# Will this change to a Trainium2 kernel pass its check?

The kernel runs 3 model parts in a row (switch, bloom560, glmedge) on the 8 cores of one Trainium2 chip. It is written with Tile and Bass and kept as a source tree under src/, which a build step joins into one file. The check builds it, runs it in the instruction-level simulator with the race detector on, and compares the outputs with a reference. The source before the change passes.

## The change

~~~diff
--- a/src/bloom560/mlp.py
+++ b/src/bloom560/mlp.py
@@ -2,6 +2,7 @@
 from src.bloom560.outproj import HALVES
 from src.common.columns import turned
 from src.common.kernel import ACTF
+from src.common.order import finished
 BANKS = ((None, 2, 7, 3), (4, 5, 6, 3))
 def up(k, side, ready=None):
     nc, a, pe, act, s = k.nc, k.a, k.pe, k.act, k.nc.scalar
@@ -49,11 +50,13 @@
     return done
 def round_partial(k, half, tick):
     k.pe.wait(k.nc.vector, tick)
-    return k.dve(k.nc.vector.tensor_copy((k.a.pp_0, k.a.pp_1)[half][:], k.a.bank((2, 7)[half])))
+    k.dve(k.nc.vector.tensor_copy((k.a.pp_0, k.a.pp_1)[half][:], k.a.bank((2, 7)[half])), by=2)
+    finished(k, k.dve, f"pp_{half}", before=1)
 def round_own(k, half, tick):
     lo, hi = HALVES[half]
     k.pe.wait(k.nc.vector, tick)
-    return k.dve(k.nc.vector.tensor_copy((k.a.y1b_0, k.a.y1b_1)[half][:], k.a.ps[:, lo:hi]))
+    k.dve(k.nc.vector.tensor_copy((k.a.y1b_0, k.a.y1b_1)[half][:], k.a.ps[:, lo:hi]), by=2)
+    finished(k, k.dve, f"y1b_{half}", before=1)
 def add_partial(k, half):
     lo, hi = HALVES[half]
     return k.pe(k.nc.tensor.matmul(k.a.ps[:, lo:hi], k.a.ident[:], (k.a.pr_0, k.a.pr_1)[half][:], start=False, stop=True, skip_group_check=True))
--- a/src/bloom560/sections.py
+++ b/src/bloom560/sections.py
@@ -42,7 +42,9 @@
         load.load_up(k, (3,))
         load.load_row_biases(k)
         load.load_down(k, range(4))
+        glm_load.load_gate(k, range(EARLIER))
         attention.attention(k)
+EARLIER = 3
 def project(k):
     nc = k.nc
     with section(
@@ -53,12 +55,10 @@
     ):
         touch(k, pe="wo2 wu2_0 wu2_1 wu2_2 wu2_3 wd2_0 wd2_1", act="hid2", dve="z3 h3t x3r")
         rest(k, "mix2")
-        glm_load.load_gate_up(k)
+        glm_load.load_gate(k, range(EARLIER, 8))
         outproj.begin(k)
         warm(k, 2, 4)
         ticks = outproj.project(k)
-        k.pe.wait(nc.sync, ticks[-1])
-        glm_load.load_down(k)
         ready = outproj.norm(k, ticks)
         finished(k, k.act, "h3t")
         finished(k, k.dve, "h3t")
@@ -73,10 +73,13 @@
     nc, v = k.nc, k.nc.vector
     with section(
         k, "bloom_neighbour",
-        pe="ps h3p hid2 hr2 wu2_0 wu2_1 wu2_2 wu2_3 wd2_0 wd2_1 wd2_2 wd2_3 part2 sum3",
+        pe="ps h3p hid2 hr2 wu2_0 wu2_1 wu2_2 wu2_3 wd2_0 wd2_1 wd2_2 wd2_3",
         act="colv w3u",
-        dve="ps colv w3g part2 x3r hid2",
+        dve="ps colv w3g",
     ):
+        rest(k, "h3t")
+        glm_load.load_up(k)
+        glm_load.load_down(k)
         gate, up = glm_mlp.Fold(k, k.a.w3g), glm_mlp.Fold(k, k.a.w3u)
         gate.multiply(on_dve=True)
         gate.add()
@@ -88,8 +91,8 @@
         finished(k, k.dve, "pq3")
         up.multiply(range(2))
         glm_front.add_kept(k, sums)
+        finished(k, k.dve, "part2", "x3r", "hid2", "hr2")
         mlp.round_partial(k, 0, mlp.down(k, 1, 0, range(4, FT), stop=True))
-        finished(k, k.dve, "pp_0")
         mlp.down(k, 1, 1, range(8), start=True)
 def rows(k):
     with section(
@@ -103,7 +106,7 @@
         finished(k, k.dve, "z4")
         up.multiply(range(2, 8))
         mlp.round_partial(k, 1, mlp.down(k, 1, 1, range(8, FT), stop=True))
-        finished(k, k.dve, "pp_1", "ps")
+        finished(k, k.dve, "ps")
         up.add(range(2), done=2)
         mlp.down(k, 0, 0, range(EARLY, FT))
 def feed(k):
@@ -114,7 +117,7 @@
     ):
         rest(k, "z4")
         mlp.round_own(k, 0, mlp.add_partial(k, 0))
-        finished(k, k.dve, "y1b_0", "ps")
+        finished(k, k.dve, "ps")
         glm_mlp.Fold(k, k.a.w3u).add(range(2, 8), done=8)
         mlp.down(k, 0, 1, range(10))
 
--- a/src/common/order.py
+++ b/src/common/order.py
@@ -13,8 +13,8 @@
             self.seen[engine] = tick
     def reset(self):
         self.n, self.seen = 0, {}
-def finished(k, counter, *names):
-    k.early.setdefault((counter.sem, counter.n), []).extend(getattr(k.a, x)[:] for x in names)
+def finished(k, counter, *names, before=0):
+    k.early.setdefault((counter.sem, counter.n - before), []).extend(getattr(k.a, x)[:] for x in names)
 @contextmanager
 def section(k, name, **uses):
     counters = dict(pe=k.pe, act=k.act, dve=k.dve, pool=k.pool)
--- a/src/common/warm.py
+++ b/src/common/warm.py
@@ -8,7 +8,7 @@
     for name in pe.split():
         nc.tensor.matmul(k.a.bank(bank)[0:1, 0:1], column(name), k.a.zeros[:, 0:1], start=True, stop=True)
     for names, eng, c, row in ((act, nc.scalar, k.act, 0), (dve, nc.vector, k.dve, 32)):
-        cells = [column(name) for name in names.split()] + [k.a.bank(spare)[row : row + 1, 0:1]]
+        cells = [column(name) for name in names.split()] + ([] if spare is None else [k.a.bank(spare)[row : row + 1, 0:1]])
         for cell in cells:
             rows = slice(0, 128) if cell.shape[0] == 128 else slice(row, row + 1)
             last = eng.activation(cell, k.a.zeros[rows, 0:1], ACTF.Copy) if eng is nc.scalar else eng.memset(cell, 0.0)
--- a/src/glmedge/front.py
+++ b/src/glmedge/front.py
@@ -1,5 +1,7 @@
 from src.common.kernel import ACTF, ALU
 from src.common.norm import mean_square
+from src.common.order import finished
+from src.common.warm import touch
 from src.bloom560.outproj import HALVES
 from src.glmedge.config import EPS, R
 def constants(k):
@@ -29,6 +31,7 @@
     for half, (c, tick) in enumerate(copied):
         c.wait(nc.tensor, tick)
         ticks.append(pe(nc.tensor.matmul(a.bank((6, 3)[half])[0:64, :], a.sum3[:], a.part2[:, 512 * half : 512 * half + 512], start=True, stop=True)))
+    finished(k, pe, "part2", "sum3")
     for half, (eng, c, copy) in enumerate(engines[::-1]):
         pe.wait(eng, ticks[half])
         c(copy(a.pq3[32:64, 512 * half : 512 * half + 512], a.bank((6, 3)[half])[32:64, :]))
@@ -40,6 +43,7 @@
         k.dve(v.tensor_tensor(a.x3r[0:32, lo:hi], a.bank((6, 3)[half])[0:32, :], a.x3r[0:32, lo:hi], op=ALU.add))
 def normalize(k):
     nc, a, v, s, dve, act = k.nc, k.a, k.nc.vector, k.nc.scalar, k.dve, k.act
+    touch(k, act="gate3 r3", dve="y1r z4", spare=None)
     for i, (lo, hi) in enumerate(HALVES):
         dve.wait(s, dve(v.tensor_tensor(a.y1r[0:32, lo:hi], a.x3r[0:32, lo:hi], a.prq3[0:32, lo:hi], op=ALU.add)))
         squared = act(mean_square(nc, s, a.gate3[0:32, 0:512], a.y1r[0:32, lo:hi], R, a.r3[0:32, i : i + 1]))
--- a/src/glmedge/load.py
+++ b/src/glmedge/load.py
@@ -1,10 +1,12 @@
-def load_gate_up(k):
-    st, a = k.stream, k.a
-    for name, tile in (("gate", a.w3g), ("up", a.w3u)):
-        w = k.ins[f"glmedge_w_{name}"][:, :].rearrange("(h p k) f -> h p k f", h=2, p=128)
-        for h in range(2):
-            for k0 in range(0, 8, 2):
-                st.load(tile, tile[:, h, k0 : k0 + 2, :], w[h, :, k0 : k0 + 2, :])
+def load_pieces(k, name, tile, pieces):
+    w = k.ins[f"glmedge_w_{name}"][:, :].rearrange("(h p k) f -> h p k f", h=2, p=128)
+    for i in pieces:
+        h, rows = i // 4, slice(2 * (i % 4), 2 * (i % 4) + 2)
+        k.stream.load(tile, tile[:, h, rows, :], w[h, :, rows, :])
+def load_gate(k, pieces):
+    load_pieces(k, "gate", k.a.w3g, pieces)
+def load_up(k):
+    load_pieces(k, "up", k.a.w3u, range(8))
 def load_down(k):
     w = k.ins["glmedge_w_down"][:, :].rearrange("(p k) f -> p k f", p=128)
     for i in range(6):
--- a/src/glmedge/mlp.py
+++ b/src/glmedge/mlp.py
@@ -59,8 +59,8 @@
             last = nc.tensor.matmul(out, a.hid3[:, m, :], a.wd3[:, m, cols], start=m == 0, stop=m == FT - 1)
         eng, c, copy = (nc.scalar, k.act, nc.scalar.copy) if n % 2 else (nc.vector, k.dve, nc.vector.tensor_copy)
         pe.wait(eng, pe(last))
-        c(copy(getattr(a, f"part3_{n}")[:], out))
-        finished(k, c, f"part3_{n}")
+        c(copy(getattr(a, f"part3_{n}")[:], out), by=2)
+        finished(k, c, f"part3_{n}", before=1)
 def rows(n):
     return slice(32 * (n // 2), 32 * (n // 2) + 16)
 def pieces(k):
@@ -75,6 +75,6 @@
     tick = k.pe(nc.tensor.matmul(total(k, n), a.same16[:], getattr(a, f"parts3_{n}")[:], start=False, stop=True))
     eng, c, copy = (nc.scalar, k.act, nc.scalar.copy) if n % 2 else (nc.vector, k.dve, nc.vector.tensor_copy)
     k.pe.wait(eng, tick)
-    c(copy(getattr(a, f"y2_{n}")[rows(n), :], total(k, n)))
-    finished(k, c, f"y2_{n}")
+    c(copy(getattr(a, f"y2_{n}")[rows(n), :], total(k, n)), by=2)
+    finished(k, c, f"y2_{n}", before=1)
 
--- a/src/glmedge/sections.py
+++ b/src/glmedge/sections.py
@@ -14,7 +14,6 @@
         bloom_mlp.down(k, 0, 1, range(10, FT))
         bloom_mlp.round_own(k, 1, bloom_mlp.add_partial(k, 1))
         finished(k, k.pe, "hid2", "pr_1", "wd2_2", "wd2_3")
-        finished(k, k.dve, "y1b_1")
         mlp.down(k, mlp.gate_up(k, turned))
 def finish(k):
     with section(k, "glm_sum", pe="ps same16 parts3_0 parts3_1 parts3_2 parts3_3 parts3_4 pick3 y1b_0 y1b_1", act="ps", dve="ps"):
--- a/src/schedule.py
+++ b/src/schedule.py
@@ -32,8 +32,8 @@
             to.swap([(a.prq3[0:32, :], a.pq3[32:64, :])])
             to.swap([(a.pr_0[:], a.pp_0[:])])
             bloom.rows(k)
+            to.gather(a.x4n[:], a.z4[1:32:2, :], repeat="R j f -> S (R j) f")
             to.swap([(a.pr_1[:], a.pp_1[:])])
-            to.gather(a.x4n[:], a.z4[1:32:2, :], repeat="R j f -> S (R j) f")
             bloom.feed(k)
             to.move(y1.moves(0))
         on_rank0(k, y0.store)
~~~

## Review

The diff gives finished a before argument and uses by=2 on several counters. This look at src/common/order.py, where finished and section are defined, asks how the early entries recorded by finished are turned into releases.

~~~text
$ cat -n src/common/order.py | sed -n '1,80p'
1	from contextlib import contextmanager
2	class Counter:
3	    def __init__(self, tc, name, engine):
4	        self.sem, self.engine, self.n = tc.alloc_semaphore(name), engine, 0
5	        self.seen = {}
6	    def __call__(self, ins, by=1):
7	        ins.then_inc(self.sem, by)
8	        self.n += by
9	        return self.n
10	    def wait(self, engine, tick):
11	        if tick > self.seen.get(engine, 0):
12	            engine.wait_ge(self.sem, tick)
13	            self.seen[engine] = tick
14	    def reset(self):
15	        self.n, self.seen = 0, {}
16	def finished(k, counter, *names):
17	    k.early.setdefault((counter.sem, counter.n), []).extend(getattr(k.a, x)[:] for x in names)
18	@contextmanager
19	def section(k, name, **uses):
20	    counters = dict(pe=k.pe, act=k.act, dve=k.dve, pool=k.pool)
21	    for c in counters.values():
22	        c.reset()
23	    k.stream.reset()
24	    k.early, done = {}, {}
25	    with k.tc.tile_critical(name=name, done=done):
26	        yield
27	        for which, names in uses.items():
28	            c = counters[which]
29	            assert c.n, (name, which)
30	            done.setdefault((c.sem, c.n), []).extend(getattr(k.a, x)[:] for x in names.split())
31	        for key, tensors in (*k.early.items(), *k.stream.done.items()):
32	            done.setdefault(key, []).extend(tensors)
~~~

Lines 27 to 32 show that finished entries and stream.done become keys of a semaphore and a count in the done dictionary given to tile_critical; rest is not in this file. This look from that call asks where the library defines tile_critical.

~~~text
$ grep -rnE 'tile_critical|\bdone\b|critical_done' lib/concourse
(library or docs, not printed)
~~~

This look at src/common/stream.py, from the k.stream.done name at line 31 of src/common/order.py, asks how the stream issues loads, how many semaphores or queues it rotates, and which counts it declares done.

~~~text
$ cat -n src/common/stream.py | sed -n '1,50p'
1	RING = 12
2	class Stream:
3	    def __init__(self, tc):
4	        self.queue = tc.nc.sync
5	        self.ring = [tc.alloc_semaphore(f"load{i}") for i in range(RING)]
6	        self.next, self.counts, self.done = 0, [0] * RING, {}
7	    def reset(self):
8	        self.counts, self.done = [0] * RING, {}
9	    def load(self, tensor, out, in_):
10	        i = self.next
11	        self.next = (i + 1) % RING
12	        sem = self.ring[i]
13	        if self.counts[i]:
14	            self.queue.wait_ge(sem, self.counts[i])
15	        self.queue.dma_start(out=out, in_=in_).then_inc(sem, 16)
16	        self.counts[i] += 16
17	        self.done.setdefault((sem, self.counts[i]), []).append(tensor[:])
18	        return sem, self.counts[i]
19	def bunch(k, loads):
20	    for _, out, in_ in loads:
21	        k.nc.scalar.dma_start(out=out, in_=in_).then_inc(k.bunch, 16)
22	    ticket = k.bunch, 16 * len(loads)
23	    k.stream.done.setdefault(ticket, []).extend(tensor[:] for tensor, _, _ in loads)
24	    return ticket
25	def landed(engine, *tickets):
26	    for sem, count in tickets:
27	        engine.wait_ge(sem, count)
28	def rest(k, name):
29	    k.stream.load(getattr(k.a, name), k.a.first_column(name)[64:65, :], k.ins["bloom560_b_o"][0:1].unsqueeze(0))
~~~

The grep pointed to tile_critical at lib/concourse/tile_rust.pyi lines 849 to 854; src/common/stream.py lines 1 to 18 showed twelve rotating semaphores on the sync queue, with a wait before each reuse within a section. This look asks what done= releases at an intermediate count, and what guards the body's accesses.

~~~text
$ cat -n lib/concourse/tile_rust.pyi | sed -n '846,925p'
(library or docs, not printed)
~~~

This look at src/bloom560/sections.py, whose sections the diff edits, asks which loads, rests and touches stand in each section, and which tiles the moved gate, up and down loads share a section with.

~~~text
$ cat -n src/bloom560/sections.py | sed -n '1,80p'
1	from src.bloom560 import attention, front, load, mlp, outproj, prepare
2	from src.bloom560.config import FT
3	from src.common.kernel import ACTF
4	from src.common.norm import LN_EXP
5	from src.common.order import finished, section
6	from src.common.stream import rest
7	from src.common.warm import touch, warm
8	from src.glmedge import front as glm_front
9	from src.glmedge import load as glm_load
10	from src.glmedge import mlp as glm_mlp
11	from src.switch import combine
12	def begin(k):
13	    with section(
14	        k, "bloom_norm",
15	        pe="ps comb back_in ident z2 zeros vrows vquads wraw2 ba2 wext2 bx2",
16	        act="ps zeros y0b mv2 z2t",
17	        dve="ps y0b st2 mv2 z2 cols bias2",
18	    ):
19	        touch(k, pe="comb", act="z2t", dve="y0b z2")
20	        k.act.wait(k.nc.scalar, k.act(k.nc.scalar.activation(k.a.y0b[:, 767:768], k.a.zeros[:, 0:1], ACTF.Copy)))
21	        rest(k, "back")
22	        load.load_up(k, (2,))
23	        warm(k, 4, 4)
24	        ticks = combine.combine(k)
25	        summed = prepare.bias_sums(k)
26	        front.norm(k, *ticks)
27	        finished(k, k.dve, "z2t")
28	        prepare.biases(k, summed)
29	def attend(k):
30	    with section(
31	        k, "bloom_attention",
32	        pe="ps ident wqkv2 zall2_0 zall2_1 zall2_2 zall2_3 vt2 qa2 qb2 k2 p2 pt2 v2 nat2 zeros",
33	        act="ps zeros bias2 qa2 vt2 v2 s2 negm2 p2 pt2 mix2",
34	        dve="ps bias2 qa2 qb2 k2 v2 alibi2 negm2 s2 pt2 rec2 nat2 mix2",
35	        pool="pick3 sum3",
36	    ):
37	        glm_front.constants(k)
38	        touch(k, pe="wqkv2", act="qa2 vt2 v2 p2", dve="k2 qb2 s2 mix2")
39	        prepare.pad(k)
40	        warm(k, 3, 4)
41	        rest(k, "z2t")
42	        load.load_up(k, (3,))
43	        load.load_row_biases(k)
44	        load.load_down(k, range(4))
45	        attention.attention(k)
46	def project(k):
47	    nc = k.nc
48	    with section(
49	        k, "bloom_outproj",
50	        pe="ps zeros ones brow2 ident y0b got2 wo2 z3 hid2 wu2_0 wu2_1 wu2_2 wu2_3 wd2_0 wd2_1",
51	        act="ps zeros mv2 shift2 z3 colv hid2 cols",
52	        dve="ps st2 mv2 shift2 z3 colv x3r",
53	    ):
54	        touch(k, pe="wo2 wu2_0 wu2_1 wu2_2 wu2_3 wd2_0 wd2_1", act="hid2", dve="z3 h3t x3r")
55	        rest(k, "mix2")
56	        glm_load.load_gate_up(k)
57	        outproj.begin(k)
58	        warm(k, 2, 4)
59	        ticks = outproj.project(k)
60	        k.pe.wait(nc.sync, ticks[-1])
61	        glm_load.load_down(k)
62	        ready = outproj.norm(k, ticks)
63	        finished(k, k.act, "h3t")
64	        finished(k, k.dve, "h3t")
65	        for lo, _ in outproj.HALVES:
66	            biased = outproj.row_bias(k, 1, lo)
67	        kept = glm_front.keep_rows(k, k.pe(biased))
68	        gelu = mlp.up(k, 0, ready)
69	        k.dve.wait(nc.tensor, kept)
70	        mlp.down(k, 0, 0, range(EARLY), gelu)
71	EARLY = 6
72	def neighbour(k):
73	    nc, v = k.nc, k.nc.vector
74	    with section(
75	        k, "bloom_neighbour",
76	        pe="ps h3p hid2 hr2 wu2_0 wu2_1 wu2_2 wu2_3 wd2_0 wd2_1 wd2_2 wd2_3 part2 sum3",
77	        act="colv w3u",
78	        dve="ps colv w3g part2 x3r hid2",
79	    ):
80	        gate, up = glm_mlp.Fold(k, k.a.w3g), glm_mlp.Fold(k, k.a.w3u)
~~~

Which tiles share memory is not yet shown. This look at src/glmedge/mlp.py, which the diff edits at the by=2 counts, asks how the Fold class reads the gate and up tiles, which waits it takes, and how the dve and act counts are formed.

~~~text
$ cat -n src/glmedge/mlp.py | sed -n '1,80p'
1	from src.common.arena import BF
2	from src.common.columns import eight
3	from src.common.kernel import ACTF, ALU
4	from src.common.order import finished
5	from src.glmedge.config import FT, KT, PIECES
6	BANKS = (2, 7, 3, 4, 5)
7	class Fold:
8	    def __init__(self, k, w):
9	        self.k, self.w, self.ticks = k, w, {}
10	    def multiply(self, tiles=range(KT), on_dve=False):
11	        k, s, v, w = self.k, self.k.nc.scalar, self.k.nc.vector, self.w
12	        for t in tiles:
13	            x, g = w[:, 0, t, :], eight(k.a, "glmedge_g_m", t)
14	            self.ticks[t] = (k.dve, k.dve(v.tensor_scalar_mul(x, x, g))) if on_dve else (k.act, k.act(s.activation(x, x, ACTF.Copy, scale=g)))
15	    def add(self, tiles=range(KT), done=0):
16	        k, v, w = self.k, self.k.nc.vector, self.w
17	        for t in tiles:
18	            if t >= done:
19	                counter, tick = self.ticks[t]
20	                counter.wait(v, tick)
21	            last = v.scalar_tensor_tensor(w[:, 0, t, :], w[:, 1, t, :], eight(k.a, "glmedge_g_m", t, 1), w[:, 0, t, :], op0=ALU.mult, op1=ALU.add)
22	        k.dve(last)
23	def turn(k):
24	    nc, a, act = k.nc, k.a, k.act
25	    ticks = []
26	    for half, bank in enumerate((5, 6)):
27	        out = a.bank(bank, dtype=BF)[:, 0:512]
28	        for t in range(4):
29	            last = nc.tensor.transpose(out[:, 128 * t : 128 * t + 128], a.x4n[:, 4 * half + t :: KT], a.ident[:])
30	        k.pe.wait(nc.scalar, k.pe(last))
31	        ticks.append(act(nc.scalar.copy(a.x4[:, 4 * half : 4 * half + 4, :], out.rearrange("p (k r) -> p k r", k=4))))
32	    return ticks
33	def gate_up(k, turned):
34	    nc, a, pe, v, s, dve, act = k.nc, k.a, k.pe, k.nc.vector, k.nc.scalar, k.dve, k.act
35	    hid = a.hid3[:].rearrange("p m t -> p (m t)")
36	    ticks = []
37	    for i, w in enumerate((a.w3g, a.w3u)):
38	        for first, n in ((0, 4), (4, 2)):
39	            for m in range(first, first + n):
40	                out = a.bank(3 + 2 * i + first // 4)[:, 128 * (m % 4) : 128 * (m % 4) + 128]
41	                for t in range(KT):
42	                    act.wait(nc.tensor, turned[i or t // 4])
43	                    last = nc.tensor.matmul(out, w[:, 0, t, m::FT], a.x4[:, t, :], start=t == 0, stop=t == KT - 1)
44	            tick = pe(last)
45	            pe.wait(v if i else s, tick)
46	            lo, hi = 128 * first, 128 * (first + n)
47	            if i == 0:
48	                gate = act(s.activation(a.gate3[:, lo:hi], a.bank(3 + first // 4)[:, 0 : hi - lo], ACTF.Silu))
49	            else:
50	                act.wait(v, gate)
51	                ticks.append(dve(v.tensor_tensor(hid[:, lo:hi], a.gate3[:, lo:hi], a.bank(5 + first // 4)[:, 0 : hi - lo], op=ALU.mult)))
52	    return ticks
53	def down(k, hid):
54	    nc, a, pe = k.nc, k.a, k.pe
55	    for n, cols in enumerate(PIECES):
56	        out = a.bank(BANKS[n])[:, 0 : cols.stop - cols.start]
57	        for m in range(FT):
58	            k.dve.wait(nc.tensor, hid[m // 4])
59	            last = nc.tensor.matmul(out, a.hid3[:, m, :], a.wd3[:, m, cols], start=m == 0, stop=m == FT - 1)
60	        eng, c, copy = (nc.scalar, k.act, nc.scalar.copy) if n % 2 else (nc.vector, k.dve, nc.vector.tensor_copy)
61	        pe.wait(eng, pe(last))
62	        c(copy(getattr(a, f"part3_{n}")[:], out))
63	        finished(k, c, f"part3_{n}")
64	def rows(n):
65	    return slice(32 * (n // 2), 32 * (n // 2) + 16)
66	def pieces(k):
67	    return [(getattr(k.a, f"y2_{n}")[rows(n), :], cols) for n, cols in enumerate(PIECES)]
68	def total(k, n):
69	    return k.a.bank(n % 2)[rows(n), 0 : PIECES[n].stop - PIECES[n].start]
70	def residual(k, n):
71	    cols, y1b = slice(PIECES[n].start % 1024, (PIECES[n].stop - 1) % 1024 + 1), (k.a.y1b_0, k.a.y1b_1)
72	    k.nc.tensor.matmul(total(k, n), k.a.pick3[0:32, :], y1b[cols.start // 512][0:32, cols.start % 512 : (cols.stop - 1) % 512 + 1], start=True, stop=False)
73	def add_up(k, n):
74	    nc, a = k.nc, k.a
75	    tick = k.pe(nc.tensor.matmul(total(k, n), a.same16[:], getattr(a, f"parts3_{n}")[:], start=False, stop=True))
76	    eng, c, copy = (nc.scalar, k.act, nc.scalar.copy) if n % 2 else (nc.vector, k.dve, nc.vector.tensor_copy)
77	    k.pe.wait(eng, tick)
78	    c(copy(getattr(a, f"y2_{n}")[rows(n), :], total(k, n)))
79	    finished(k, c, f"y2_{n}")
~~~

The library stub gave only the signature, so intermediate releases are unanswered; Fold.multiply (lines 10 to 14) issues activations without any wait on a load, while the diff puts load_up into bloom_neighbour itself. This look asks what stands between the section's start and up.multiply.

~~~text
$ cat -n src/bloom560/sections.py | sed -n '72,125p'
72	def neighbour(k):
73	    nc, v = k.nc, k.nc.vector
74	    with section(
75	        k, "bloom_neighbour",
76	        pe="ps h3p hid2 hr2 wu2_0 wu2_1 wu2_2 wu2_3 wd2_0 wd2_1 wd2_2 wd2_3 part2 sum3",
77	        act="colv w3u",
78	        dve="ps colv w3g part2 x3r hid2",
79	    ):
80	        gate, up = glm_mlp.Fold(k, k.a.w3g), glm_mlp.Fold(k, k.a.w3u)
81	        gate.multiply(on_dve=True)
82	        gate.add()
83	        mlp.pick_rows(k, 0)
84	        gelu = mlp.up(k, 1)
85	        nc.scalar.preload_act_table_set(LN_EXP)
86	        sums = glm_front.sum_rows(k, mlp.rows_down(k, mlp.pick_rows(k, 1, gelu)), lambda: mlp.down(k, 1, 0, range(4), gelu, start=True))
87	        finished(k, k.act, "ps", "hid2", "cols", "part2", "pq3")
88	        finished(k, k.dve, "pq3")
89	        up.multiply(range(2))
90	        glm_front.add_kept(k, sums)
91	        mlp.round_partial(k, 0, mlp.down(k, 1, 0, range(4, FT), stop=True))
92	        finished(k, k.dve, "pp_0")
93	        mlp.down(k, 1, 1, range(8), start=True)
94	def rows(k):
95	    with section(
96	        k, "bloom_rows",
97	        pe="ps hid2 wd2_1 wd2_2 wd2_3",
98	        act="colv w3u r3 gate3 y1r",
99	        dve="colv w3u x3r prq3 y1r r3",
100	    ):
101	        up = glm_mlp.Fold(k, k.a.w3u)
102	        glm_front.normalize(k)
103	        finished(k, k.dve, "z4")
104	        up.multiply(range(2, 8))
105	        mlp.round_partial(k, 1, mlp.down(k, 1, 1, range(8, FT), stop=True))
106	        finished(k, k.dve, "pp_1", "ps")
107	        up.add(range(2), done=2)
108	        mlp.down(k, 0, 0, range(EARLY, FT))
109	def feed(k):
110	    with section(
111	        k, "bloom_mlp",
112	        pe="ps ident hid2 pr_0 wd2_0 wd2_1 wd2_2",
113	        dve="w3u colv",
114	    ):
115	        rest(k, "z4")
116	        mlp.round_own(k, 0, mlp.add_partial(k, 0))
117	        finished(k, k.dve, "y1b_0", "ps")
118	        glm_mlp.Fold(k, k.a.w3u).add(range(2, 8), done=8)
119	        mlp.down(k, 0, 1, range(10))
~~~

The same Fold lines also leave open whether some other place waits on the load ring. This look over the whole of src, following wait_ge and landed from src/common/stream.py, asks for the complete list of raw waits and their engines.

~~~text
$ grep -rnE 'wait_ge|landed|\.ring|stream\.load|load_up|rest\(' src
src/bloom560/sections.py:21:        rest(k, "back")
src/bloom560/sections.py:22:        load.load_up(k, (2,))
src/bloom560/sections.py:41:        rest(k, "z2t")
src/bloom560/sections.py:42:        load.load_up(k, (3,))
src/bloom560/sections.py:55:        rest(k, "mix2")
src/bloom560/sections.py:115:        rest(k, "z4")
src/bloom560/load.py:11:        k.stream.load(k.a.wo2, k.a.wo2[:, 4 * h : 4 * h + 4, :], w[:, 4 * h : 4 * h + 4, :])
src/bloom560/load.py:12:def load_up(k, chunks):
src/bloom560/load.py:16:        k.stream.load(tile, tile[:], w[c, :, :, :])
src/bloom560/load.py:21:        k.stream.load(tile, tile[:], w[c, :, :, :])
src/bloom560/load.py:24:        k.stream.load(k.a.brow2, k.a.brow2[0:1, i, :], k.ins[f"bloom560_{name}"][:].unsqueeze(0))
src/switch/experts.py:53:                nc.tensor.wait_ge(*got[m // 4])
src/switch/sections.py:7:from src.common.stream import landed, rest
src/switch/sections.py:37:        nc.tensor.wait_ge(*got_s)
src/switch/sections.py:50:        columns.load_rest(k)
src/switch/sections.py:83:            nc.vector.wait_ge(*ticket)
src/switch/sections.py:94:        rest(k, "mix1b")
src/switch/sections.py:109:        rows = columns.turn_rest(k, a.bank(7)[:, 420:])
src/switch/sections.py:111:        columns.copy_rest(k, a.bank(7)[:, 420:], rows)
src/switch/sections.py:125:        rest(k, "sent")
src/switch/sections.py:128:        bloom_load.load_up(k, (0, 1))
src/switch/front.py:11:    return dict.fromkeys(range(first, first + n), k.stream.load(k.a.x1all, k.a.x1all[:, first : first + n, :], x[:, i : i + n, :]))
src/switch/front.py:21:        eng.wait_ge(*self.got[i])
src/switch/load.py:13:        k.stream.load(wo1, out, w[head, :, :, :])
src/switch/load.py:15:    k.stream.load(k.a.xo, k.a.xo[:], src(k.ins["switch_x"], k.pid_sp * (32 * D), (256 * D, 4), (D, 32), (1, D)))
src/switch/load.py:20:    return [k.stream.load(tile, tile[:, n * i : n * i + n, :], w[:, n * i : n * i + n, :]) for i in range(3)]
src/switch/qkv.py:12:    return {m: k.stream.load(a.w_raw, a.w_raw[:, m, :, :], ins[f"switch_w_{'qkv'[m]}"][:, :].rearrange("(p k) c -> p k c", p=128)) for m in names}
src/switch/qkv.py:16:        g.wait_ge(*got[m])
src/common/stream.py:5:        self.ring = [tc.alloc_semaphore(f"load{i}") for i in range(RING)]
src/common/stream.py:12:        sem = self.ring[i]
src/common/stream.py:14:            self.queue.wait_ge(sem, self.counts[i])
src/common/stream.py:25:def landed(engine, *tickets):
src/common/stream.py:27:        engine.wait_ge(sem, count)
src/common/stream.py:28:def rest(k, name):
src/common/stream.py:29:    k.stream.load(getattr(k.a, name), k.a.first_column(name)[64:65, :], k.ins["bloom560_b_o"][0:1].unsqueeze(0))
src/common/order.py:12:            engine.wait_ge(self.sem, tick)
src/common/columns.py:11:def load_rest(k):
src/common/columns.py:29:def turn_rest(k, out):
src/common/columns.py:36:def copy_rest(k, out, tick):
src/common/kernel.py:17:        return self.stream.load(self.a.index, self.a.index[0:1, 0:1], self.nc.partition_id_tensor[0:1, 0:1].bitcast(I32))
(42 lines in all)
~~~

The stub did not say how done= releases tiles or whether a body's own accesses are ordered. This look in docs, from the tile_critical name in src/common/order.py line 25, asks which pages state those two rules.

~~~text
$ grep -rnE 'tile_critical|done=' docs
(library or docs, not printed)
~~~

The docs grep pointed to docs/trainium-docs/programming-models/02-tile.md lines 118 to 160, and the src grep, of which 40 of 42 lines are printed, showed waits on a load ticket in the switch files and on the queue itself. This look asks whether done= orders a body's own load before that body's reader.

~~~text
$ cat -n docs/trainium-docs/programming-models/02-tile.md | sed -n '116,175p'
(library or docs, not printed)
~~~

Lines 116 to 169 of 02-tile.md showed that Tile puts no waits between the instructions of one body; the kernel has to order these itself, so w3u stands unordered after the change. This look, following w3g, w3u, wd3 and h3t, asks where they are placed.

~~~text
$ grep -rnE 'w3g|w3u|wd3|h3t|wo2|got2|part2|gate3|wqkv2|alloc_sbuf_tensor_at' src/common
src/common/arena.py:24:                setattr(self, name, nc.alloc_sbuf_tensor_at(name, [128, *free], dtype, offset=base + offset))
~~~

This look over src, following w3u from act="colv w3u" at line 77 of src/bloom560/sections.py, asks which lines name w3u or Fold and whether one of them could carry a wait for its load.

~~~text
$ grep -rnE 'w3u|w3g|wd3|Fold|stream\.done|\.next\b' src
src/bloom560/sections.py:77:        act="colv w3u",
src/bloom560/sections.py:78:        dve="ps colv w3g part2 x3r hid2",
src/bloom560/sections.py:80:        gate, up = glm_mlp.Fold(k, k.a.w3g), glm_mlp.Fold(k, k.a.w3u)
src/bloom560/sections.py:98:        act="colv w3u r3 gate3 y1r",
src/bloom560/sections.py:99:        dve="colv w3u x3r prq3 y1r r3",
src/bloom560/sections.py:101:        up = glm_mlp.Fold(k, k.a.w3u)
src/bloom560/sections.py:113:        dve="w3u colv",
src/bloom560/sections.py:118:        glm_mlp.Fold(k, k.a.w3u).add(range(2, 8), done=8)
src/common/stream.py:6:        self.next, self.counts, self.done = 0, [0] * RING, {}
src/common/stream.py:10:        i = self.next
src/common/stream.py:11:        self.next = (i + 1) % RING
src/common/stream.py:23:    k.stream.done.setdefault(ticket, []).extend(tensor[:] for tensor, _, _ in loads)
src/common/order.py:31:        for key, tensors in (*k.early.items(), *k.stream.done.items()):
src/glmedge/sections.py:8:        pe="ps w3g w3u x4n x4 hid3 wd3 ident",
src/glmedge/mlp.py:7:class Fold:
src/glmedge/mlp.py:37:    for i, w in enumerate((a.w3g, a.w3u)):
src/glmedge/mlp.py:59:            last = nc.tensor.matmul(out, a.hid3[:, m, :], a.wd3[:, m, cols], start=m == 0, stop=m == FT - 1)
src/glmedge/plan.py:4:    **stack(W0 + 16_384, ("w3g", [2, 8, 768], BF), ("w3u", [2, 8, 768], BF), end=WU2),
src/glmedge/plan.py:5:    **stack(WO2, ("wd3", [6, 2048], BF), end=A0),
src/glmedge/load.py:3:    for name, tile in (("gate", a.w3g), ("up", a.w3u)):
src/glmedge/load.py:11:        k.stream.load(k.a.wd3, k.a.wd3[:, i, :], w[:, i, :])
~~~

The last results showed no line naming w3u or Fold that waits for a load ticket, and load_pieces in the diff discards the ticket. The placement stacks at src/glmedge/plan.py lines 4 and 5 were seen without the neighbouring tiles, so the overlap of moved loads stays open. Does the unordered w3u access decide the check?

## Verdict

1. The change moves the w3u loads from bloom_outproj into bloom_neighbour, where up.multiply(range(2)) also stands (sections.py:89).
2. Before, the loads and the multiply stood in different sections. Stream.done listed w3u at its ring counts (stream.py:17, order.py:31), so Tile added the wait at the section's edge.
3. Now both are in one body. 02-tile.md lines 118 and 169 leave that order to the kernel. Stream.load returns a ticket (stream.py:18), and load_pieces drops it. Fold.multiply (glmedge/mlp.py:10-14) reads and overwrites w3u[:, 0, 0:2, :] on nc.scalar without a wait on the ticket that load_pieces drops. The first up piece writes exactly those columns on nc.sync (h=0, rows 0:2). The queue's own wait at stream.py:14 orders nc.sync alone.
4. Gate is still loaded in earlier sections, so the edge into bloom_neighbour covers gate.multiply. wd3 is read in glmedge/mlp.py:59, called from glmedge/sections.py, a later section.
5. by=2 with before=1: the lower value is first passed by the same increment (order.py:6-9).
6. Open: the neighbours of w3g and wd3 in plan.py:4-5 in the attention section, the touches in normalize, the earlier gather against the queues, and the dropped wait on ticks[-1]. These are likely harmless or secondary; step 3 weighs most.

Forecast: data race.

## The check

~~~text
tile_stack_switch_bloom560_glmedge.py: 40 modules, 1927 lines
E   concourse.bass_interp.WorkerRaceCondition: Worker process crashed during simulation: 1 (exit code 1), 2 (exit code 1), 3 (exit code 1), 4 (exit code 1), 5 (exit code 1), 6 (exit code 1), 7 (exit code 1), 8 (exit code 1)
E   Worker 1 raised bass_rust.RaceCondition: Single-core race (core 0)
E   READ(timed_kernel/w3u_231) without proper synchronization with prior op WRITE(timed_kernel/w3u_231) that updates load7 to 96, but this READ only waited on load7 >= 80. The prior op is SDMA packets on HWDGE queue of SP (qSPDynamicHW) engines 0,1,2,3,4,5,6,7,8,9,10,11,12,13,14,15 (#68 on engine 0).
E   Prior Instruction I-3130 :  SP DMACopy wait:S[load7]>=80 out=[dt.bfloat16@timed_kernel/w3u_231_set:[[12288, 128], [1, 1536]]] in=[dt.bfloat16@glmedge_w_up_set:[[6144, 128], [1, 1536]]] queue=qSPDynamicHW mode=Copy oob_is_err=True cce_op=AluOpType.bypass single_packet=False ant_dge_precooked=True  update:S[load7]+=16 layer=timed_kernel
E   Current Instruction I-3382 : ACT Activation out=[dt.bfloat16@timed_kernel/w3u_231_set:[[12288, 128], [1, 768]]] in=[dt.bfloat16@timed_kernel/w3u_231_set:[[12288, 128], [1, 768]], 0, dt.float32@timed_kernel/colv_221_set+38:[[70, 128], [1, 1]], 0] func=ActivationFunctionType.Copy  update:S[act]++1 layer=timed_kernel
E   Prior WRITE AP: PhysicalAccessPattern(ap=[[12288, 128], [1, 1536]], offset=0, dtype=dt.bfloat16, dynamic_ap_info=None, memref='timed_kernel/w3u_231', memsetref='timed_kernel/w3u_231_set', shape_register=None, bass_ap=None)
E   Current READ AP: PhysicalAccessPattern(ap=[[12288, 128], [1, 768]], offset=0, dtype=dt.bfloat16, dynamic_ap_info=None, memref='timed_kernel/w3u_231', memsetref='timed_kernel/w3u_231_set', shape_register=None, bass_ap=None)
E   Shadow view of prior WRITE:1704
E   Shadow view of current READ:1802
E   Prior Instruction Traceback:
E     File "test_sim_stack_switch_bloom560_glmedge.py", line 1161, in test_tile_stack_switch_bloom560_glmedge
E       _rtest()
E     File "test_sim_stack_switch_bloom560_glmedge.py", line 867, in test_tile_stack_switch_bloom560_glmedge
E       _ret = tile_stack_switch_bloom560_glmedge_kernel(tc, ins, outs)
E     File "src/main.py:32, in tile_stack_switch_bloom560_glmedge_kernel
E       schedule__run(k)
E     File "src/schedule.py:31, in schedule__run
E       bloom560_sections__neighbour(k)
E     File "src/bloom560/sections.py:81, in bloom560_sections__neighbour
E       glmedge_load__load_up(k)
E     File "src/glmedge/load.py:9, in glmedge_load__load_up
E       glmedge_load__load_pieces(k, "up", k.a.w3u, range(8))
E     File "src/glmedge/load.py:5, in glmedge_load__load_pieces
E       k.stream.load(tile, tile[:, h, rows, :], w[h, :, rows, :])
E     File "src/common/stream.py:15, in load
E       self.queue.dma_start(out=out, in_=in_).then_inc(sem, 16)
E   Current Instruction Traceback:
E     File "test_sim_stack_switch_bloom560_glmedge.py", line 1161, in test_tile_stack_switch_bloom560_glmedge
E       _rtest()
E     File "test_sim_stack_switch_bloom560_glmedge.py", line 867, in test_tile_stack_switch_bloom560_glmedge
E       _ret = tile_stack_switch_bloom560_glmedge_kernel(tc, ins, outs)
E     File "src/main.py:32, in tile_stack_switch_bloom560_glmedge_kernel
E       schedule__run(k)
E     File "src/schedule.py:31, in schedule__run
E       bloom560_sections__neighbour(k)
E     File "src/bloom560/sections.py:92, in bloom560_sections__neighbour
E       up.multiply(range(2))
E     File "src/glmedge/mlp.py:14, in multiply
E       self.ticks[t] = (k.dve, k.dve(v.tensor_scalar_mul(x, x, g))) if on_dve else (k.act, k.act(s.activation(x, x, common_kernel__ACTF.Copy, scale=g)))
E   caused by RuntimeError: in instruction I-3382: OpDebugInfo(OpDebugInfoData { op_name: None, tensorizer_id: None, filename: Some("tile_stack_switch_bloom560_glmedge.py"), lineno: Some(995), bass_funcname: Some("glmedge_mlp__Fold.multiply"), kernel_name: Some("test_tile_stack_switch_bloom560_glmedge:timed_kernel"), 
E   (The other workers' errors are in this exception's `raised`, and on stderr.)
1 failed
~~~

## Finding the cause

The run answered that the race fires: the ACT activation I-3382 reads w3u while the SP load I-3130 raises load7 to 96. This look, following the stack of w3g, w3u and wd3 in src/glmedge/plan.py, asks which tiles the plan files place at the same bases.

~~~text
$ grep -rnE 'stack\(|^[A-Z0-9_, ]+ = |WO2|WU2|A0' src
src/main.py:8:PAIRS, ALL = ("core_a", "core_b"), ("core_a", "core_b", "hbm")
src/bloom560/config.py:1:D, DIN, F = 1024, 768, 2048
src/bloom560/config.py:2:KT, KIN, FT = D // 128, DIN // 128, F // 128
src/bloom560/config.py:3:EPS = 1e-5
src/bloom560/config.py:4:BIG = 1.0e30
src/bloom560/sections.py:47:EARLIER = 3
src/bloom560/sections.py:71:EARLY = 6
src/bloom560/mlp.py:6:BANKS = ((None, 2, 7, 3), (4, 5, 6, 3))
src/bloom560/plan.py:1:from src.common.arena import A0, BF, F32, W0, WO2, WQ2, WU2, stack
src/bloom560/plan.py:2:PLAN = {
src/bloom560/plan.py:3:    **{f"wu2_{c}": (WU2 + at, [2, 2048], BF) for c, at in enumerate((0, 8192, 24_576, 32_768))},
src/bloom560/plan.py:4:    **{f"wd2_{c}": (at, [4, 1024], BF) for c, at in enumerate((WU2 + 40_960, WU2 + 49_152, W0, W0 + 8192))},
src/bloom560/plan.py:5:    **stack(WO2, ("wo2", [8, 1024], BF)),
src/bloom560/plan.py:6:    **stack(WQ2, ("wraw2", [3, 6, 128], BF), ("wqkv2", [6, 3, 128], BF), end=A0),
src/bloom560/plan.py:7:    **stack(WU2 + 16_384, ("wext2", [3, 6, 128], BF), end=WU2 + 21_504),
src/bloom560/plan.py:8:    **stack(W0 + 40_960, ("s2", [2, 1024], F32), ("p2", [2, 1024], BF), ("pt2", [2, 1024], BF), end=W0 + 57_344),
src/bloom560/plan.py:9:    **stack(W0 + 57_344, ("alibi2", [2, 1024], F32), end=WU2),
src/bloom560/plan.py:10:    **stack(
src/bloom560/plan.py:11:        A0,
src/bloom560/plan.py:13:        ("vt2", [1024], BF), ("v2", [8, 2, 65], BF), ("nat2", [4, 64], BF), end=A0 + 22_016,
src/bloom560/plan.py:15:    **stack(A0 + 22_016, *((f"zall2_{b}", [8, 6, 32], BF) for b in range(4)), ("mix2", [8, 128], BF), ("got2", [8, 128], BF)),
src/bloom560/plan.py:16:    **stack(A0 + 4608, ("h3p", [8, 128], BF), ("pp_0", [512], BF), ("pp_1", [512], BF), ("pr_0", [512], BF), ("pr_1", [512], BF), end=A0 + 22_016),
src/bloom560/plan.py:17:    **stack(A0 + 22_016, ("hid2", [32, 128], BF), ("h3t", [8, 128], BF), ("z3", [1024], BF)),
src/bloom560/plan.py:18:    **stack(A0 + 38_944, ("y1b_0", [512], BF), ("y1b_1", [512], BF), ("brow2", [2, 1024], BF), end=A0 + 45_088),
src/bloom560/plan.py:19:    **stack(
src/bloom560/plan.py:20:        A0 + 47_136,
src/bloom560/plan.py:21:        ("colv", [70], F32), ("ba2", [6], BF), ("bx2", [6], BF), ("negm2", [16], F32), ("rec2", [8], F32), ("bias2", [4], F32), ("st2", [4, 6], F32), ("mv2", [2], F32), ("shift2", [1], F32), end=A0 + 48_160,
src/bloom560/outproj.py:6:HALVES = ((0, 512), (512, 1024))
src/bloom560/qkv.py:4:Q, K, V, TURNED = range(4)
src/switch/config.py:1:T, D, F, E = 1024, 768, 1536, 8
src/switch/config.py:2:KT = D // 128
src/switch/config.py:3:FT = F // 128
src/switch/config.py:4:EPS = 1e-6
src/switch/config.py:5:SLOTS = 176
src/switch/config.py:6:WINDOW = 32
src/switch/front.py:6:TURNED = (0, 4, 5)
src/switch/front.py:7:ON_ACT = (1, 3, 4, 5)
src/switch/plan.py:1:from src.common.arena import A0, BF, F32, I32, W0, WU2, stack
src/switch/plan.py:3:E0 = W0
src/switch/plan.py:4:N0 = WU2 + 37_376
(115 lines in all)
~~~

The race message leaves open which other accesses of the changed sections lack an order. This look at src/glmedge/front.py, edited by the diff, asks which tiles sum_rows, add_kept and normalize access, and whether the new touches fit them.

~~~text
$ cat -n src/glmedge/front.py | sed -n '1,65p'
1	from src.common.kernel import ACTF, ALU
2	from src.common.norm import mean_square
3	from src.common.order import finished
4	from src.common.warm import touch
5	from src.bloom560.outproj import HALVES
6	from src.glmedge.config import EPS, R
7	def constants(k):
8	    a, g, pool = k.a, k.nc.gpsimd, k.pool
9	    ramp = lambda out, step, base: pool(g.affine_select(out=out, in_=out, pattern=[[step, 16]], compare_op=ALU.not_equal, fill=1.0, base=base, channel_multiplier=1))
10	    g.memset(a.pick3[:], 0.0)
11	    pool.wait(g, pool(g.memset(a.sum3[:], 0.0)))
12	    ramp(a.pick3[:], -2, -1)
13	    for q in range(4):
14	        for side in range(2):
15	            last = ramp(a.sum3[:, 32 * side + 1 : 32 * side + 32 : 2], -1, -32 * q - 16 * side)
16	        pool.wait(g, last)
17	def keep_rows(k, tick):
18	    v, a = k.nc.vector, k.a
19	    k.pe.wait(v, tick)
20	    for lo, hi in HALVES:
21	        last = v.tensor_copy(a.x3r[0:32, lo:hi], a.ps[0:32, lo:hi])
22	    return k.dve(last)
23	def sum_rows(k, parts, between):
24	    nc, a, pe, v, s = k.nc, k.a, k.pe, k.nc.vector, k.nc.scalar
25	    engines = ((v, k.dve, v.tensor_copy), (s, k.act, s.copy))
26	    copied, ticks = [], []
27	    for half, (eng, c, copy) in enumerate(engines):
28	        pe.wait(eng, parts[half])
29	        copied.append((c, c(copy(a.part2[:, 512 * half : 512 * half + 512], a.bank(4 + half)))))
30	    between()
31	    for half, (c, tick) in enumerate(copied):
32	        c.wait(nc.tensor, tick)
33	        ticks.append(pe(nc.tensor.matmul(a.bank((6, 3)[half])[0:64, :], a.sum3[:], a.part2[:, 512 * half : 512 * half + 512], start=True, stop=True)))
34	    finished(k, pe, "part2", "sum3")
35	    for half, (eng, c, copy) in enumerate(engines[::-1]):
36	        pe.wait(eng, ticks[half])
37	        c(copy(a.pq3[32:64, 512 * half : 512 * half + 512], a.bank((6, 3)[half])[32:64, :]))
38	    return ticks
39	def add_kept(k, ticks):
40	    v, a = k.nc.vector, k.a
41	    for half, (lo, hi) in enumerate(HALVES):
42	        k.pe.wait(v, ticks[half])
43	        k.dve(v.tensor_tensor(a.x3r[0:32, lo:hi], a.bank((6, 3)[half])[0:32, :], a.x3r[0:32, lo:hi], op=ALU.add))
44	def normalize(k):
45	    nc, a, v, s, dve, act = k.nc, k.a, k.nc.vector, k.nc.scalar, k.dve, k.act
46	    touch(k, act="gate3 r3", dve="y1r z4", spare=None)
47	    for i, (lo, hi) in enumerate(HALVES):
48	        dve.wait(s, dve(v.tensor_tensor(a.y1r[0:32, lo:hi], a.x3r[0:32, lo:hi], a.prq3[0:32, lo:hi], op=ALU.add)))
49	        squared = act(mean_square(nc, s, a.gate3[0:32, 0:512], a.y1r[0:32, lo:hi], R, a.r3[0:32, i : i + 1]))
50	        act.wait(s, squared)
51	        if i == 0:
52	            first = squared
53	    act.wait(v, first)
54	    dve.wait(s, dve(v.tensor_scalar(a.r3[0:32, 0:1], a.r3[0:32, 0:1], EPS, None, op0=ALU.add)))
55	    act.wait(s, act(s.activation(a.r3[0:32, 1:2], a.r3[0:32, 1:2], ACTF.Ln, bias=a.r3[0:32, 0:1])))
56	    act.wait(v, act(s.activation(a.r3[0:32, 0:1], a.r3[0:32, 1:2], ACTF.Exp, scale=-0.5)))
57	    return dve(v.tensor_scalar_mul(a.z4[0:32, :], a.y1r[0:32, :], a.r3[0:32, 0:1]))
~~~

The same race message shows the neighbour section called from src/schedule.py line 31. This look at that file asks in which order sections, swaps and gathers stand around it.

~~~text
$ cat -n src/schedule.py | sed -n '1,60p'
1	from concourse import mybir
2	from src.bloom560 import sections as bloom
3	from src.common.exchange import Blocks, Rows, exchange, on_rank0, relay
4	from src.glmedge import mlp as glm_mlp
5	from src.glmedge import sections as glm
6	from src.switch import sections as switch
7	from src.switch.fallback import fallback, read_flag
8	HEADS, ROWS = "R p S t -> S p R t", "R (S j) a f -> S (R j) a f"
9	def run(k):
10	    a = k.a
11	    y0, y1 = Rows(k, [a.y0b], k.outs[0]), Rows(k, [a.y1b_0, a.y1b_1], k.outs[1])
12	    y2 = Blocks(k, glm_mlp.pieces(k), a.y2all, k.outs[2])
13	    with k.tc.manual_schedule():
14	        switch.attend(k)
15	        exchange(k, [(a.got1a[0:64], a.mix1a[0:64]), (a.got1b[64:128], a.mix1b[64:128])], rearrange=HEADS)
16	        switch.dispatch(k)
17	        exchange(k, [(a.sent_in[:], a.sent[:])], rearrange=ROWS, sizes=dict(j=16))
18	        switch.expert(k)
19	        exchange(k, [(a.back_in[:], a.back[:])], rearrange=ROWS, sizes=dict(j=16))
20	        fallback(k, read_flag(k))
21	        bloom.begin(k)
22	        quarters = enumerate((a.zall2_0, a.zall2_1, a.zall2_2, a.zall2_3))
23	        exchange(k, [(out[:].rearrange("p r k t -> p r (k t)"), a.z2t[:, b, :, :].rearrange("p k t -> p (k t)")) for b, out in quarters], repeat="R p f -> S p R f")
24	        bloom.attend(k)
25	        y0.own()
26	        exchange(k, [(a.got2[:], a.mix2[:])], rearrange=HEADS)
27	        bloom.project(k)
28	        outs = [a.h3p[:], a.prq3[0:32, :], a.pr_0[:], a.x4n[:], a.pr_1[:], *(every for _, every, _ in y0.moves() + y1.moves(0))]
29	        with relay(k, outs) as to:
30	            to.swap([(a.h3p[:], a.h3t[:])], y0.moves())
31	            bloom.neighbour(k)
32	            to.swap([(a.prq3[0:32, :], a.pq3[32:64, :])])
33	            to.swap([(a.pr_0[:], a.pp_0[:])])
34	            bloom.rows(k)
35	            to.gather(a.x4n[:], a.z4[1:32:2, :], repeat="R j f -> S (R j) f")
36	            to.swap([(a.pr_1[:], a.pp_1[:])])
37	            bloom.feed(k)
38	            to.move(y1.moves(0))
39	        on_rank0(k, y0.store)
40	        on_rank0(k, lambda: y1.store(0))
41	        glm.feed(k)
42	        on_rank0(k, y1.own)
43	        parts = [(getattr(a, f"parts3_{n}")[:], getattr(a, f"part3_{n}")[:]) for n in range(len(glm_mlp.PIECES))]
44	        last = lambda: (glm.finish(k), y2.own())
45	        exchange(k, parts, y1.moves(1), lambda: y1.store(1), last, y2.moves(), rearrange="R (S j) f -> S (R j) f", sizes=dict(j=16))
46	        on_rank0(k, y2.store, mybir.EngineType.Activation)
~~~

The race message names the load at src/bloom560/sections.py line 81 and the multiply at line 92. This look at the changed section asks for the lines before them.

~~~text
$ cat -n src/bloom560/sections.py | sed -n '1,80p'
1	from src.bloom560 import attention, front, load, mlp, outproj, prepare
2	from src.bloom560.config import FT
3	from src.common.kernel import ACTF
4	from src.common.norm import LN_EXP
5	from src.common.order import finished, section
6	from src.common.stream import rest
7	from src.common.warm import touch, warm
8	from src.glmedge import front as glm_front
9	from src.glmedge import load as glm_load
10	from src.glmedge import mlp as glm_mlp
11	from src.switch import combine
12	def begin(k):
13	    with section(
14	        k, "bloom_norm",
15	        pe="ps comb back_in ident z2 zeros vrows vquads wraw2 ba2 wext2 bx2",
16	        act="ps zeros y0b mv2 z2t",
17	        dve="ps y0b st2 mv2 z2 cols bias2",
18	    ):
19	        touch(k, pe="comb", act="z2t", dve="y0b z2")
20	        k.act.wait(k.nc.scalar, k.act(k.nc.scalar.activation(k.a.y0b[:, 767:768], k.a.zeros[:, 0:1], ACTF.Copy)))
21	        rest(k, "back")
22	        load.load_up(k, (2,))
23	        warm(k, 4, 4)
24	        ticks = combine.combine(k)
25	        summed = prepare.bias_sums(k)
26	        front.norm(k, *ticks)
27	        finished(k, k.dve, "z2t")
28	        prepare.biases(k, summed)
29	def attend(k):
30	    with section(
31	        k, "bloom_attention",
32	        pe="ps ident wqkv2 zall2_0 zall2_1 zall2_2 zall2_3 vt2 qa2 qb2 k2 p2 pt2 v2 nat2 zeros",
33	        act="ps zeros bias2 qa2 vt2 v2 s2 negm2 p2 pt2 mix2",
34	        dve="ps bias2 qa2 qb2 k2 v2 alibi2 negm2 s2 pt2 rec2 nat2 mix2",
35	        pool="pick3 sum3",
36	    ):
37	        glm_front.constants(k)
38	        touch(k, pe="wqkv2", act="qa2 vt2 v2 p2", dve="k2 qb2 s2 mix2")
39	        prepare.pad(k)
40	        warm(k, 3, 4)
41	        rest(k, "z2t")
42	        load.load_up(k, (3,))
43	        load.load_row_biases(k)
44	        load.load_down(k, range(4))
45	        glm_load.load_gate(k, range(EARLIER))
46	        attention.attention(k)
47	EARLIER = 3
48	def project(k):
49	    nc = k.nc
50	    with section(
51	        k, "bloom_outproj",
52	        pe="ps zeros ones brow2 ident y0b got2 wo2 z3 hid2 wu2_0 wu2_1 wu2_2 wu2_3 wd2_0 wd2_1",
53	        act="ps zeros mv2 shift2 z3 colv hid2 cols",
54	        dve="ps st2 mv2 shift2 z3 colv x3r",
55	    ):
56	        touch(k, pe="wo2 wu2_0 wu2_1 wu2_2 wu2_3 wd2_0 wd2_1", act="hid2", dve="z3 h3t x3r")
57	        rest(k, "mix2")
58	        glm_load.load_gate(k, range(EARLIER, 8))
59	        outproj.begin(k)
60	        warm(k, 2, 4)
61	        ticks = outproj.project(k)
62	        ready = outproj.norm(k, ticks)
63	        finished(k, k.act, "h3t")
64	        finished(k, k.dve, "h3t")
65	        for lo, _ in outproj.HALVES:
66	            biased = outproj.row_bias(k, 1, lo)
67	        kept = glm_front.keep_rows(k, k.pe(biased))
68	        gelu = mlp.up(k, 0, ready)
69	        k.dve.wait(nc.tensor, kept)
70	        mlp.down(k, 0, 0, range(EARLY), gelu)
71	EARLY = 6
72	def neighbour(k):
73	    nc, v = k.nc, k.nc.vector
74	    with section(
75	        k, "bloom_neighbour",
76	        pe="ps h3p hid2 hr2 wu2_0 wu2_1 wu2_2 wu2_3 wd2_0 wd2_1 wd2_2 wd2_3",
77	        act="colv w3u",
78	        dve="ps colv w3g",
79	    ):
80	        rest(k, "h3t")
~~~

The race message passes through load_up at line 9 and load_pieces at line 5 of src/glmedge/load.py. This look at the changed file asks for the lines that drop the ticket which Stream.load returns.

~~~text
$ cat -n src/glmedge/load.py | sed -n '1,16p'
1	def load_pieces(k, name, tile, pieces):
2	    w = k.ins[f"glmedge_w_{name}"][:, :].rearrange("(h p k) f -> h p k f", h=2, p=128)
3	    for i in pieces:
4	        h, rows = i // 4, slice(2 * (i % 4), 2 * (i % 4) + 2)
5	        k.stream.load(tile, tile[:, h, rows, :], w[h, :, rows, :])
6	def load_gate(k, pieces):
7	    load_pieces(k, "gate", k.a.w3g, pieces)
8	def load_up(k):
9	    load_pieces(k, "up", k.a.w3u, range(8))
10	def load_down(k):
11	    w = k.ins["glmedge_w_down"][:, :].rearrange("(p k) f -> p k f", p=128)
12	    for i in range(6):
13	        k.stream.load(k.a.wd3, k.a.wd3[:, i, :], w[:, i, :])
~~~

The plan lines put w3g below W0 + 40,960, where s2 starts, and load_pieces drops the ticket at line 5 of src/glmedge/load.py. This look at the changed bloom_neighbour and bloom_rows asks where piece 0 of w3u is first used and which lines a wait must precede.

~~~text
$ cat -n src/bloom560/sections.py | sed -n '78,124p'
78	        dve="ps colv w3g",
79	    ):
80	        rest(k, "h3t")
81	        glm_load.load_up(k)
82	        glm_load.load_down(k)
83	        gate, up = glm_mlp.Fold(k, k.a.w3g), glm_mlp.Fold(k, k.a.w3u)
84	        gate.multiply(on_dve=True)
85	        gate.add()
86	        mlp.pick_rows(k, 0)
87	        gelu = mlp.up(k, 1)
88	        nc.scalar.preload_act_table_set(LN_EXP)
89	        sums = glm_front.sum_rows(k, mlp.rows_down(k, mlp.pick_rows(k, 1, gelu)), lambda: mlp.down(k, 1, 0, range(4), gelu, start=True))
90	        finished(k, k.act, "ps", "hid2", "cols", "part2", "pq3")
91	        finished(k, k.dve, "pq3")
92	        up.multiply(range(2))
93	        glm_front.add_kept(k, sums)
94	        finished(k, k.dve, "part2", "x3r", "hid2", "hr2")
95	        mlp.round_partial(k, 0, mlp.down(k, 1, 0, range(4, FT), stop=True))
96	        mlp.down(k, 1, 1, range(8), start=True)
97	def rows(k):
98	    with section(
99	        k, "bloom_rows",
100	        pe="ps hid2 wd2_1 wd2_2 wd2_3",
101	        act="colv w3u r3 gate3 y1r",
102	        dve="colv w3u x3r prq3 y1r r3",
103	    ):
104	        up = glm_mlp.Fold(k, k.a.w3u)
105	        glm_front.normalize(k)
106	        finished(k, k.dve, "z4")
107	        up.multiply(range(2, 8))
108	        mlp.round_partial(k, 1, mlp.down(k, 1, 1, range(8, FT), stop=True))
109	        finished(k, k.dve, "ps")
110	        up.add(range(2), done=2)
111	        mlp.down(k, 0, 0, range(EARLY, FT))
112	def feed(k):
113	    with section(
114	        k, "bloom_mlp",
115	        pe="ps ident hid2 pr_0 wd2_0 wd2_1 wd2_2",
116	        dve="w3u colv",
117	    ):
118	        rest(k, "z4")
119	        mlp.round_own(k, 0, mlp.add_partial(k, 0))
120	        finished(k, k.dve, "ps")
121	        glm_mlp.Fold(k, k.a.w3u).add(range(2, 8), done=8)
122	        mlp.down(k, 0, 1, range(10))
~~~

normalize now calls touch with spare=None at src/glmedge/front.py line 46. This look at src/common/warm.py asks whether touch waits for its own writes before the same tiles are used again in bloom_rows.

~~~text
$ cat -n src/common/warm.py | sed -n '1,30p'
1	from src.common.kernel import ACTF
2	def warm(k, bank, n):
3	    out = k.a.bank(bank) if isinstance(bank, int) else bank
4	    for _ in range(n):
5	        k.nc.tensor.matmul(out, k.a.zeros[:, 0:128], k.a.zeros[:], start=True, stop=True)
6	def touch(k, pe="", act="", dve="", bank=7, spare=6):
7	    nc, column = k.nc, k.a.first_column
8	    for name in pe.split():
9	        nc.tensor.matmul(k.a.bank(bank)[0:1, 0:1], column(name), k.a.zeros[:, 0:1], start=True, stop=True)
10	    for names, eng, c, row in ((act, nc.scalar, k.act, 0), (dve, nc.vector, k.dve, 32)):
11	        cells = [column(name) for name in names.split()] + ([] if spare is None else [k.a.bank(spare)[row : row + 1, 0:1]])
12	        for cell in cells:
13	            rows = slice(0, 128) if cell.shape[0] == 128 else slice(row, row + 1)
14	            last = eng.activation(cell, k.a.zeros[rows, 0:1], ACTF.Copy) if eng is nc.scalar else eng.memset(cell, 0.0)
15	        c.wait(eng, c(last))
16	    return k.dve.n
~~~

src/common/warm.py lines 10 to 15 wait for the touched cells but read zeros on ACT, and the act list of bloom_rows at line 101 does not name zeros. This look at check.log, whose build stage covers done=, asks whether a warning names zeros or kept drains.

~~~text
$ grep -rnE '[Ww]arn|drain|zeros|leaves out|not list' check.log
1:WARNING: tile_critical section (traced at src/common/order.py:25) still waits and drains, because done= leaves out timed_kernel/zeros_104
590:WARNING  concourse:_compat.py:1116 tile_critical section (traced at src/common/order.py:25) still waits and drains, because done= leaves out timed_kernel/zeros_104
~~~

This look over src asks where zeros is placed and which done lists name it, following the read at line 14 of src/common/warm.py.

~~~text
$ grep -rnE 'zeros|"gate3"|"r3"|"z4"|"y1r"' src
src/bloom560/sections.py:15:        pe="ps comb back_in ident z2 zeros vrows vquads wraw2 ba2 wext2 bx2",
src/bloom560/sections.py:16:        act="ps zeros y0b mv2 z2t",
src/bloom560/sections.py:20:        k.act.wait(k.nc.scalar, k.act(k.nc.scalar.activation(k.a.y0b[:, 767:768], k.a.zeros[:, 0:1], ACTF.Copy)))
src/bloom560/sections.py:32:        pe="ps ident wqkv2 zall2_0 zall2_1 zall2_2 zall2_3 vt2 qa2 qb2 k2 p2 pt2 v2 nat2 zeros",
src/bloom560/sections.py:33:        act="ps zeros bias2 qa2 vt2 v2 s2 negm2 p2 pt2 mix2",
src/bloom560/sections.py:52:        pe="ps zeros ones brow2 ident y0b got2 wo2 z3 hid2 wu2_0 wu2_1 wu2_2 wu2_3 wd2_0 wd2_1",
src/bloom560/sections.py:53:        act="ps zeros mv2 shift2 z3 colv hid2 cols",
src/bloom560/sections.py:106:        finished(k, k.dve, "z4")
src/bloom560/sections.py:118:        rest(k, "z4")
src/switch/experts.py:44:def down(k, hid, zeros, got):
src/switch/experts.py:46:    k.pool.wait(nc.tensor, zeros)
src/switch/sections.py:14:        pe="ps ident zeros six x1all h1t w_raw qa1 qb1 k1 p1 pt1 v1 nat1 flip",
src/switch/sections.py:90:        pe="ps ident selg compact xo got1a got1b wo1 sel h1 zeros below mown owner mine ones split blocks nrowb six eight sloperow",
src/switch/sections.py:91:        act="ps zeros junk_s rr h1",
src/switch/sections.py:117:        pe="ps sent_in compact hc w_e_gate w_e_up hid1 w_e_down expand eo zeros",
src/switch/sections.py:118:        act="ps zeros colv hc relu1 eo back wraw2 wqkv2",
src/common/warm.py:5:        k.nc.tensor.matmul(out, k.a.zeros[:, 0:128], k.a.zeros[:], start=True, stop=True)
src/common/warm.py:9:        nc.tensor.matmul(k.a.bank(bank)[0:1, 0:1], column(name), k.a.zeros[:, 0:1], start=True, stop=True)
src/common/warm.py:14:            last = eng.activation(cell, k.a.zeros[rows, 0:1], ACTF.Copy) if eng is nc.scalar else eng.memset(cell, 0.0)
src/common/constants.py:14:    ("zeros", [512], BF),
src/common/constants.py:18:ALL = "side ident flip below blocks ones zeros count pos16 counti row16 same16 owner"
src/common/constants.py:24:    g.memset(a.zeros[:], 0.0)
src/glmedge/plan.py:7:    **stack(A0 + 1536, ("z4", [1024], BF)),
src/glmedge/plan.py:9:    **stack(A0 + 10_752, ("y1r", [1024], BF)),
src/glmedge/plan.py:11:    **stack(A0 + 30_208, ("hid3", [6, 128], BF), ("gate3", [768], F32), ("x4", [8, 128], BF), ("junk3", [512], BF), end=A0 + 38_400),
src/glmedge/plan.py:13:    **stack(A0 + 38_400, ("r3", [2], F32), end=A0 + 38_944),
~~~

check.log line 1 answered that one section still waits and drains because done= leaves out zeros, likely bloom_rows, whose act list lacks it; the src lines confirm that only a touch there reads zeros on ACT. Does a wait on the first w3u ticket cure the race, and does naming zeros remove the warning?

The detector names I-3382, the ACT activation on w3u from Fold.multiply (src/glmedge/mlp.py:14, called at src/bloom560/sections.py:92), against I-3130, the SP load of w3u that raises load7 to 96, while ACT was ordered only behind load7 >= 80. The change calls load_up at sections.py:81, in the same bloom_neighbour body as the multiply, and Tile adds no waits between the instructions of a body. load_pieces (src/glmedge/load.py:5) drops the ticket of Stream.load. Tiles 0 and 1 are piece 0 (h=0, rows 0:2), so its ticket suffices for up.multiply(range(2)). Separately, the new touch in normalize reads zeros on ACT, which the bloom_rows list omits; that likely causes the logged wait and drain.

~~~diff
--- a/src/bloom560/sections.py
+++ b/src/bloom560/sections.py
@@ -78,7 +78,7 @@
         dve="ps colv w3g",
     ):
         rest(k, "h3t")
-        glm_load.load_up(k)
+        loaded = glm_load.load_up(k)
         glm_load.load_down(k)
         gate, up = glm_mlp.Fold(k, k.a.w3g), glm_mlp.Fold(k, k.a.w3u)
         gate.multiply(on_dve=True)
@@ -89,6 +89,7 @@
         sums = glm_front.sum_rows(k, mlp.rows_down(k, mlp.pick_rows(k, 1, gelu)), lambda: mlp.down(k, 1, 0, range(4), gelu, start=True))
         finished(k, k.act, "ps", "hid2", "cols", "part2", "pq3")
         finished(k, k.dve, "pq3")
+        nc.scalar.wait_ge(*loaded[0])
         up.multiply(range(2))
         glm_front.add_kept(k, sums)
         finished(k, k.dve, "part2", "x3r", "hid2", "hr2")
@@ -98,7 +99,7 @@
     with section(
         k, "bloom_rows",
         pe="ps hid2 wd2_1 wd2_2 wd2_3",
-        act="colv w3u r3 gate3 y1r",
+        act="zeros colv w3u r3 gate3 y1r",
         dve="colv w3u x3r prq3 y1r r3",
     ):
         up = glm_mlp.Fold(k, k.a.w3u)
--- a/src/glmedge/load.py
+++ b/src/glmedge/load.py
@@ -1,12 +1,14 @@
 def load_pieces(k, name, tile, pieces):
     w = k.ins[f"glmedge_w_{name}"][:, :].rearrange("(h p k) f -> h p k f", h=2, p=128)
+    tickets = []
     for i in pieces:
         h, rows = i // 4, slice(2 * (i % 4), 2 * (i % 4) + 2)
-        k.stream.load(tile, tile[:, h, rows, :], w[h, :, rows, :])
+        tickets.append(k.stream.load(tile, tile[:, h, rows, :], w[h, :, rows, :]))
+    return tickets
 def load_gate(k, pieces):
     load_pieces(k, "gate", k.a.w3g, pieces)
 def load_up(k):
-    load_pieces(k, "up", k.a.w3u, range(8))
+    return load_pieces(k, "up", k.a.w3u, range(8))
 def load_down(k):
     w = k.ins["glmedge_w_down"][:, :].rearrange("(p k) f -> p k f", p=128)
     for i in range(6):
~~~

The wait orders the activation on tiles 0 and 1 of w3u behind the load of piece 0, so the reported race should be gone. The later uses of w3u stand in later sections, where Tile adds the waits. The check likely passes, and the drain warning that names zeros likely disappears.

~~~text
tile_stack_switch_bloom560_glmedge.py: 40 modules, 1930 lines
Relative error of output 0 in the simulator: 4.141e-03
Relative error of output 1 in the simulator: 6.897e-03
Relative error of output 2 in the simulator: 7.866e-03
1 passed
~~~

The fix was run again with one part left out at a time (lines of the changed kernel):
- src/bloom560/sections.py:81: needed; without it: E   NameError: name 'loaded' is not defined
- src/bloom560/sections.py:92: needed; without it: E   concourse.bass_interp.WorkerRaceCondition: Worker process crashed during simulation: 1 (exit code 1), 2 (exit code 1), 3 (exit code 1), 4 (exit code 1), 5 (exit code 1), 6 (exit code 1), 7 (exit c
- src/bloom560/sections.py:101: not needed, the check passes without it.
- src/glmedge/load.py:3: needed; without it: E   NameError: name 'tickets' is not defined
- src/glmedge/load.py:5: needed; without it: E   TypeError: 'NoneType' object is not subscriptable
- src/glmedge/load.py:9: needed; without it: E   TypeError: 'NoneType' object is not subscriptable

What is left of the fix, which passes:

~~~diff
--- a/src/bloom560/sections.py
+++ b/src/bloom560/sections.py
@@ -78,7 +78,7 @@
         dve="ps colv w3g",
     ):
         rest(k, "h3t")
-        glm_load.load_up(k)
+        loaded = glm_load.load_up(k)
         glm_load.load_down(k)
         gate, up = glm_mlp.Fold(k, k.a.w3g), glm_mlp.Fold(k, k.a.w3u)
         gate.multiply(on_dve=True)
@@ -89,6 +89,7 @@
         sums = glm_front.sum_rows(k, mlp.rows_down(k, mlp.pick_rows(k, 1, gelu)), lambda: mlp.down(k, 1, 0, range(4), gelu, start=True))
         finished(k, k.act, "ps", "hid2", "cols", "part2", "pq3")
         finished(k, k.dve, "pq3")
+        nc.scalar.wait_ge(*loaded[0])
         up.multiply(range(2))
         glm_front.add_kept(k, sums)
         finished(k, k.dve, "part2", "x3r", "hid2", "hr2")
--- a/src/glmedge/load.py
+++ b/src/glmedge/load.py
@@ -1,12 +1,14 @@
 def load_pieces(k, name, tile, pieces):
     w = k.ins[f"glmedge_w_{name}"][:, :].rearrange("(h p k) f -> h p k f", h=2, p=128)
+    tickets = []
     for i in pieces:
         h, rows = i // 4, slice(2 * (i % 4), 2 * (i % 4) + 2)
-        k.stream.load(tile, tile[:, h, rows, :], w[h, :, rows, :])
+        tickets.append(k.stream.load(tile, tile[:, h, rows, :], w[h, :, rows, :]))
+    return tickets
 def load_gate(k, pieces):
     load_pieces(k, "gate", k.a.w3g, pieces)
 def load_up(k):
-    load_pieces(k, "up", k.a.w3u, range(8))
+    return load_pieces(k, "up", k.a.w3u, range(8))
 def load_down(k):
     w = k.ins["glmedge_w_down"][:, :].rearrange("(p k) f -> p k f", p=128)
     for i in range(6):
~~~

## Why

The change moves the w3u loads on nc.sync from bloom_outproj into bloom_neighbour, where Fold.multiply (src/glmedge/mlp.py) reads tiles 0 and 1 of w3u on nc.scalar. By 02-tile.md, Tile adds no waits between the instructions of a tile_critical body. In the changed src/glmedge/load.py, load_pieces drops the ticket of Stream.load, and no wait on it stands before the multiply. The race detector reported RaceCondition on core 0: the load raises load7 to 96, while the activation had waited only for load7 >= 80. With nc.scalar.wait_ge(*loaded[0]) before up.multiply(range(2)) the check passed; without that line WorkerRaceCondition returned.

In these runs, the multiply of w3u tiles 0 and 1 held with its load in an earlier section or with a wait on that load's ticket in the shared body, and raced with neither.

Read before the verdict: src/common/order.py:1-80, src/common/stream.py:1-50, lib/concourse/tile_rust.pyi:846-925, src/bloom560/sections.py:1-80, src/glmedge/mlp.py:1-80, src/bloom560/sections.py:72-125, docs/trainium-docs/programming-models/02-tile.md:116-175.
